# Will this change to a Trainium2 kernel pass its check?

The kernel runs 3 model parts in a row (ditl, mixerb, mamba370) on the 8 cores of one Trainium2 chip. It is written with Tile and Bass and kept as a source tree under src/, which a build step joins into one file. The check builds it, runs it in the instruction-level simulator with the race detector on, and compares the outputs with a reference. The source before the change passes.

## The change

~~~diff
--- a/src/common/exchange.py
+++ b/src/common/exchange.py
@@ -1,6 +1,6 @@
 BUFFER = {
     "mod_a": "mod_all_a", "mod_b": "mod_all_b",
-    "mix_b": "mix_all_b", "mix_a": "mix_all_a",
+    "att_b_0": "part_all_b_0", "att_b_1": "part_all_b_1", "att_a_0": "part_all_a_0", "att_a_1": "part_all_a_1",
     "h2_b": "h2_all_b", "root_b": "root_all_b", "h2_a": "h2_all_a", "root_a": "root_all_a",
     "part_b_0": "part_all_b_0", "part_b_1": "part_all_b_1", "part_a_0": "part_all_a_0", "part_a_1": "part_all_a_1",
     "y0_b": "y0_all_b", "y0_rest": "y0_rest_b", "y0_a": "y0_all_a",
@@ -28,9 +28,9 @@
     def scatter(self, name, mine):
         dims = " ".join("abcd"[: len(mine.shape) - 2])
         self._send(name, mine, rearrange=f"R p S {dims} -> S p R {dims}")
-    def scatter_parts(self, name):
+    def scatter_parts(self, name, mine=None):
         for half in ("_0", "_1"):
-            self.scatter(name + half, self.prog.sb(name + half))
+            self.scatter(name + half, self.prog.sb((mine or name) + half))
     def let_pass(self, buffer):
         nc = self.prog.nc
         nc.gpsimd.keepalive_nop([nc.gpsimd.lower_ap(self.prog.sb(buffer)[:])])
--- a/src/common/memory_map.py
+++ b/src/common/memory_map.py
@@ -59,7 +59,8 @@
 _put("w_q", [128, 8, 128], BF16, "boot", "qkv")
 _put("w_k", [128, 8, 128], BF16, "boot", "qkv")
 _put("w_v", [128, 8, 128], BF16, "boot", "qkv")
-_put("w_o", [128, 8, 1024], BF16, "boot", "proj")
+_put("w_o", [128, 1024], BF16, "boot", "attn")
+_at["next"] += 14_336
 _put("w_up", [128, 8, 512], BF16, "boot", "ffn")
 for _n in "01":
     _put("w_dn_" + _n, [128, 2, 1024], BF16, "boot", "sum0")
@@ -99,7 +100,7 @@
 for _h in "ba":
     _put("hid_" + _h, [128, 4, 256], BF16, "ffn", "sum0", at=_x - 8192 if _h == "b" else None)
     for _n in "01":
-        _put(f"part_{_h}_{_n}", [128, 8, 4, 32], BF16, "ffn", "sum1")
+        _put(f"part_{_h}_{_n}", [128, 8, 4, 32], BF16, "attn", "sum1")
 _put("rows_t", [1, 4, 768], BF16, "proj", "sum0", at=WORK)
 _put("w_up2", [128, 8, 512], BF16, "proj", "ffn", at=BUFFERS["hT"][0])
 _put("pre", [128, 4, 256], F32, "ffn", "ffn", at=BUFFERS["w_q"][0])
@@ -148,7 +149,6 @@
 _put("mod_all_a", [128, 8, 16], F32, "boot", "end", at=164_864)
 _put("mod_all_b", [128, 8, 32], F32, "boot", "end")
 for _h in "ba":
-    _put("mix_all_" + _h, [128, 8, 32], BF16, "boot", "end")
     _put("h2_all_" + _h, [128, 8, 8, 32], BF16, "boot", "sum1")
     for _n in "01":
         _put(f"part_all_{_h}_{_n}", [128, 8, 4, 32], BF16, "boot", "sum1")
--- a/src/common/mlp.py
+++ b/src/common/mlp.py
@@ -20,7 +20,7 @@
         made.append(act.up(nc.scalar.activation(hid[:, m, :], pre[:, m, :], ACTF.Gelu_apprx_tanh, bias=bias[:, m : m + 1])))
     return made
 def down_parts(prog, sec, w, hid, parts, made, groups, free=(), midway=None):
-    nc, pe, act, dve = prog.nc, prog.pe, prog.act, prog.dve
+    nc, pe, act, dve, copied = prog.nc, prog.pe, prog.act, prog.dve, {}
     last = hid.shape[1] - 1
     for m in range(last + 1):
         pe.after(made[m] if made else None)
@@ -41,10 +41,12 @@
             lane.after(ready)
             m_copy = lane.up(nc.vector.tensor_copy(dst, src) if lane is dve else nc.scalar.copy(dst, src))
             sec.free(m_copy, part)
+            copied[bank] = m_copy
             sec.hold(lane, prog.banks.pair(bank // 2))
             if midway and i == len(groups) // 2 - 1:
                 midway()
     sec.hold(pe, hid)
+    return copied
 def rows_of(w):
     return [w[:, m, :] for m in range(w.shape[1])]
 def add_up(prog, sec, out, parts, begun=False):
--- a/src/ditl/attention.py
+++ b/src/ditl/attention.py
@@ -1,5 +1,6 @@
 from concourse import mybir
 from src.common import idle
+from src.common.mlp import down_parts
 from src.ditl import mod, own, qkv
 from src.ditl.config import HALF, ROW_AT
 ALU, ACTF, BF16 = mybir.AluOpType, mybir.ActivationFunctionType, mybir.dt.bfloat16
@@ -7,6 +8,7 @@
 UNITS = [(qt, head) for half in (1, 0) for head in (0, 1) for qt in (2 * half, 2 * half + 1)]
 S_BANKS, ST_BANKS, O_BANKS = (0, 1, 2), (3, 4, 5), (6, 7)
 TURN_AT = 512
+PARTS = ((4, (0, 1)), (3, (2, 3)), (0, (4, 5)), (5, (6, 7)))
 def attend(prog):
     sb, pe, act, dve = prog.sb, prog.pe, prog.act, prog.dve
     with prog.section("attention") as sec:
@@ -29,6 +31,7 @@
         a.scale("b")
         a.exped[2] = mod.rest(prog, sec, a.exped[2])
         a.turn("b")
+        a.project("b")
         a.scores(5, 6, 7)
         a.rows(2)
         idle.keep_warm(prog, sec, ST_BANKS[0], 1)
@@ -40,8 +43,9 @@
         a.values(3)
         a.scale("a")
         a.turn("a")
+        a.project("a")
         queries = [a.queries(g) for g in range(4)]
-        sec.hold(pe, *queries, *prog.both("kz"), sb("val"), sb("ident"), sb("neg_max"), *prog.both("probT"), sb("mixed"))
+        sec.hold(pe, *queries, *prog.both("kz"), sb("val"), sb("ident"), sb("neg_max"), *prog.both("probT"), sb("mixed"), sb("w_o"))
         sec.hold(act, *queries, *prog.both("probT"), *prog.banks.pairs)
         sec.hold(dve, sb("stat2"), sb("neg_max"), sb("val"), sb("mixed"), sb("qz_a1"), *prog.banks.pairs)
 class Attention:
@@ -109,5 +113,10 @@
             inst = nc.tensor.transpose(out[:, i, :], sb("mixed")[:, i, :], sb("ident")[:])
         dve.after(pe.up(inst))
         self.sent = dve.up(nc.vector.tensor_copy(dest[:].rearrange("p (b r) t -> p b (r t)", b=2), out))
-        self.sec.free(self.sent, dest)
+    def project(self, half):
+        sb, sec = self.prog.sb, self.sec
+        mix = sb("mixT_" + half)[:].rearrange("p r t -> p (r t)").unsqueeze(1)
+        copied = down_parts(self.prog, sec, [sb("w_o")[:]], mix, self.prog.both("part_" + half), [self.sent], PARTS, free=(None, None, None, self.exped[2]))
+        self.max[3] = copied[0]
+        self.exped[1], self.exped[2], self.exped[3] = (copied[b] for b in (4, 5, 3))
 
--- a/src/ditl/loads.py
+++ b/src/ditl/loads.py
@@ -21,8 +21,8 @@
     mod, w = sb("w_mod_b"), ins["ditl_w_mod"]
     parts = [(mod[:, i : i + 1024], w[:, 2048 + i : 3072 + i]) for i in range(0, 4096, 1024)]
     down = ins["ditl_w_down"]
-    mats = [matrix(sb(n), ins["ditl_" + n][:, :], run=1024) for n in ("w_o", "w_up")]
-    return [(mod, parts)] + mats + [matrix(sb(f"w_dn_{i}"), down[256 * i : 256 * i + 256, :]) for i in range(2)]
+    out = [(mod, parts), (sb("w_o"), [(sb("w_o")[:], ins["ditl_w_o"][:, :])]), matrix(sb("w_up"), ins["ditl_w_up"][:, :], run=1024)]
+    return out + [matrix(sb(f"w_dn_{i}"), down[256 * i : 256 * i + 256, :], run=1024) for i in range(2)]
 def sliced(prog):
     sb, ins, pid = prog.sb, prog.ins, prog.rank["pool"]
     own = [(sb("xo")[32 * i : 32 * i + 32, :], ins["ditl_x"][bass.ds(pid * 32 + 256 * i, 32), :]) for i in range(2)]
@@ -31,5 +31,5 @@
     cores = ("core_a", "core_b", "hbm")
     out = {"ditl_" + n: (None, cores) for n in ("cond", "w_q", "w_k", "w_v", "w_up")}
     out |= {"ditl_" + n: (cores,) for n in ("b_q", "b_k", "b_v", "b_up")}
-    return out | {"ditl_w_mod": (cores, None), "ditl_w_down": (cores, None)}
+    return out | {"ditl_" + n: (cores, None) for n in ("w_mod", "w_o", "w_down")}
 
--- a/src/ditl/plan.py
+++ b/src/ditl/plan.py
@@ -12,7 +12,7 @@
     attention.attend(prog)
     prog.exchange.gather("mod_b", prog.sb("mod_mine_b"))
     for half in "ba":
-        prog.exchange.scatter("mix_" + half, prog.sb("mixT_" + half))
+        prog.exchange.scatter_parts("att_" + half, "part_" + half)
     mod.add_rest(prog)
     own.biases(prog)
 def project(prog):
--- a/src/ditl/proj.py
+++ b/src/ditl/proj.py
@@ -1,6 +1,7 @@
 from concourse import mybir
 from src.common import idle
 from src.common.elementwise import along
+from src.common.mlp import add_up
 from src.common.own_norm import center, deviation, squares
 from src.ditl import fold
 from src.ditl.config import EPS, FT, GATE1, OWN
@@ -15,7 +16,7 @@
         idle.keep_warm(prog, sec, WARM_BANK, 2)
         squares(prog, sec, sb("h2_b")[:], center(prog, sec, sb("h2_b"), sb("x1h_b"), SUM_BANK, rounded))
         complete(prog, sec, "b")
-        sec.hold(pe, sb("w_o"), sb("mix_all_b"), sb("b_o_row"), sb("ones_row"))
+        sec.hold(pe, sb("b_o_row"), sb("ones_row"))
         sec.hold(dve, sb("mod"), sb("xoT"))
 def second(prog):
     sb, pe, dve = prog.sb, prog.pe, prog.dve
@@ -31,24 +32,14 @@
         idle.keep_warm(prog, sec, WARM_BANK, 2)
         deviation(prog, sec, sb("root_a"), range(FT), EPS, SQUARE_BANK, squared, rooted)
         idle.keep_warm(prog, sec, WARM_BANK, 7)
-        sec.hold(pe, sb("w_o"), sb("mix_all_a"), sb("b_o_row"), sb("ones_row"))
+        sec.hold(pe, sb("b_o_row"), sb("ones_row"))
         sec.hold(dve, sb("mod"), sb("xoT"))
 def attend_out(prog, sec, half):
-    nc, pe, w, mix = prog.nc, prog.pe, prog.sb("w_o"), prog.sb("mix_all_" + half)
-    bias, ones = prog.sb("b_o_row"), prog.sb("ones_row")[0:1, 0:OWN]
+    nc, bias, ones = prog.nc, prog.sb("b_o_row"), prog.sb("ones_row")[0:1, 0:OWN]
+    outs = [prog.banks.f32(b)[:, 0 : 4 * OWN] for b in BANKS[half]]
     for i in range(FT):
-        out = prog.banks.f32(BANKS[half][i // 4])[:, i % 4 * OWN : (i % 4 + 1) * OWN]
-        nc.tensor.matmul(out, bias[:, i * 128 : (i + 1) * 128], ones, start=i % 4 == 0, stop=False, skip_group_check=True)
-    done = []
-    for b in range(2):
-        out = prog.banks.f32(BANKS[half][b])
-        for ft in range(4):
-            for s in range(FT):
-                f = (4 * b + ft) * 128
-                inst = nc.tensor.matmul(out[:, ft * OWN : (ft + 1) * OWN], w[:, s, f : f + 128], mix[:, s, :],
-                                        start=False, stop=s == FT - 1, skip_group_check=True)
-        done.append(pe.up(inst))
-    return done
+        nc.tensor.matmul(outs[i // 4][:, i % 4 * OWN : (i % 4 + 1) * OWN], bias[:, i * 128 : (i + 1) * 128], ones, start=i % 4 == 0, stop=False, skip_group_check=True)
+    return [add_up(prog, sec, out, [part], begun=True) for out, part in zip(outs, prog.both("part_all_" + half))]
 def own_of(half):
     return slice(OWN, 2 * OWN) if half == "b" else slice(0, OWN)
 def residual(prog, sec, half, done):
~~~

## Review

The diff adds a.project to the function attend and rewires self.max and self.exped entries to copies out of down_parts. Which banks do the scores steps use around those calls, and which waits do max and exped carry?

~~~text
$ cat -n src/ditl/attention.py | sed -n '1,80p'
1	from concourse import mybir
2	from src.common import idle
3	from src.ditl import mod, own, qkv
4	from src.ditl.config import HALF, ROW_AT
5	ALU, ACTF, BF16 = mybir.AluOpType, mybir.ActivationFunctionType, mybir.dt.bfloat16
6	X = mybir.AxisListType.X
7	UNITS = [(qt, head) for half in (1, 0) for head in (0, 1) for qt in (2 * half, 2 * half + 1)]
8	S_BANKS, ST_BANKS, O_BANKS = (0, 1, 2), (3, 4, 5), (6, 7)
9	TURN_AT = 512
10	def attend(prog):
11	    sb, pe, act, dve = prog.sb, prog.pe, prog.act, prog.dve
12	    with prog.section("attention") as sec:
13	        a = Attention(prog, sec)
14	        a.scores(0, 1, 2)
15	        v = [qkv.values(prog, sec, 0)]
16	        a.scores(3)
17	        a.rows(0)
18	        v.append(qkv.values(prog, sec, 1))
19	        a.exponentials(0)
20	        a.rows(1)
21	        v.append(qkv.values(prog, sec, 2))
22	        qkv.copy_values(prog, 0, v[1])
23	        a.exponentials(1)
24	        v.append(qkv.values(prog, sec, 3))
25	        a.ready = qkv.copy_values(prog, 1, v[3])
26	        a.scores(4)
27	        a.values(0)
28	        a.values(1)
29	        a.scale("b")
30	        a.exped[2] = mod.rest(prog, sec, a.exped[2])
31	        a.turn("b")
32	        a.scores(5, 6, 7)
33	        a.rows(2)
34	        idle.keep_warm(prog, sec, ST_BANKS[0], 1)
35	        a.exponentials(2)
36	        a.rows(3, dve)
37	        a.exponentials(3)
38	        own.turn(prog, sec, a.filled[3])
39	        a.values(2)
40	        a.values(3)
41	        a.scale("a")
42	        a.turn("a")
43	        queries = [a.queries(g) for g in range(4)]
44	        sec.hold(pe, *queries, *prog.both("kz"), sb("val"), sb("ident"), sb("neg_max"), *prog.both("probT"), sb("mixed"))
45	        sec.hold(act, *queries, *prog.both("probT"), *prog.banks.pairs)
46	        sec.hold(dve, sb("stat2"), sb("neg_max"), sb("val"), sb("mixed"), sb("qz_a1"), *prog.banks.pairs)
47	class Attention:
48	    def __init__(self, prog, sec):
49	        self.prog, self.sec = prog, sec
50	        self.max, self.filled, self.exped, self.valued = {}, {}, {}, {}
51	        self.tiles = 0
52	    def queries(self, group):
53	        return self.prog.sb(f"qz_{'ba'[group // 2]}{group % 2}")
54	    def scores(self, *units):
55	        prog, nc, sb, pe, dve = self.prog, self.prog.nc, self.prog.sb, self.prog.pe, self.prog.dve
56	        for u in units:
57	            (qt, head), out = UNITS[u], prog.banks.f32(S_BANKS[u % 3])
58	            pe.after(self.max.get(u - 3), self.filled.get((u - 3) // 2))
59	            m = pe.up(nc.tensor.matmul(out, self.queries(u // 2)[:, qt % 2 * 128 : (qt % 2 + 1) * 128], sb(f"kz_{head}")[:], start=True, stop=True))
60	            dve.after(m)
61	            self.max[u] = dve.up(nc.vector.tensor_reduce(sb("neg_max")[:, u : u + 1], out, X, ALU.max, negate=True))
62	    def rows(self, group, lane=None):
63	        prog, nc, sb, pe, lane = self.prog, self.prog.nc, self.prog.sb, self.prog.pe, lane or self.prog.act
64	        at, bank = ROW_AT[group % 2], prog.banks.f32(S_BANKS[(2 * group + 1) % 3])
65	        pe.after(self.max[2 * group + 1])
66	        for i in range(2):
67	            u = 2 * group + i
68	            inst = nc.tensor.matmul(bank[at : at + 1, i * 128 : (i + 1) * 128], sb("neg_max")[:, u : u + 1], sb("ident")[:], start=True, stop=True)
69	        lane.after(pe.up(inst))
70	        dst, src = self.queries(group)[at : at + 1, :], bank[at : at + 1, 0:HALF]
71	        self.filled[group] = lane.up(nc.scalar.copy(dst, src) if lane is prog.act else nc.vector.tensor_copy(dst, src))
72	    def exponentials(self, group):
73	        prog, nc, sb, pe, act, head = self.prog, self.prog.nc, self.prog.sb, self.prog.pe, self.prog.act, group % 2
74	        prob = sb(f"probT_{head}")
75	        pe.after(self.filled[group])
76	        for pair in range(2):
77	            n = self.tiles
78	            self.tiles += 1
79	            out = prog.banks.f32(ST_BANKS[n % 3])
80	            pe.after(self.exped.get(n - 3))
~~~

The printed part shows that scores use banks 0-2 through self.max, and ST tiles use banks 3-5 through self.exped. It does not show the banks of scale, values and turn. Which banks and waits do the remaining lines of the class use, before project reuses banks 4, 3, 0 and 5?

~~~text
$ cat -n src/ditl/attention.py | sed -n '80,114p'
80	            pe.after(self.exped.get(n - 3))
81	            for i in range(2):
82	                kt = 2 * pair + i
83	                inst = nc.tensor.matmul(out[:, i * HALF : (i + 1) * HALF], sb(f"kz_{head}")[:, kt * 128 : (kt + 1) * 128], self.queries(group)[:],
84	                                        start=True, stop=True)
85	            act.after(pe.up(inst), self.valued.get(group - 2))
86	            self.exped[n] = act.up(nc.scalar.activation(prob[:, 2 * pair : 2 * pair + 2, :].rearrange("p k q -> p (k q)"), out, ACTF.Exp))
87	    def values(self, group):
88	        prog, nc, sb, pe, head = self.prog, self.prog.nc, self.prog.sb, self.prog.pe, group % 2
89	        prob = sb(f"probT_{head}")
90	        pe.after(self.exped[2 * group + 1], self.ready, self.sent if group == 2 else None)
91	        for i in range(2):
92	            out = prog.banks.f32(O_BANKS[i])[:, head * 66 : head * 66 + 65]
93	            for kt in range(4):
94	                inst = nc.tensor.matmul(out, prob[:, kt, i * 128 : (i + 1) * 128], sb("val")[:, kt, head, 0:65], start=kt == 0, stop=kt == 3)
95	        self.valued[group] = pe.up(inst)
96	    def scale(self, half):
97	        prog, nc, sb, dve = self.prog, self.prog.nc, self.prog.sb, self.prog.dve
98	        out = prog.banks.wide(O_BANKS[0] // 2, 132).rearrange("p b (h e) -> p b h e", h=2)
99	        inv = sb("stat2")[:].rearrange("p (b h) -> p b h", b=2)
100	        dve.after(self.valued[1 if half == "b" else 3])
101	        dve.after(dve.up(nc.vector.reciprocal(inv, out[:, :, :, 64])))
102	        self.scaled = dve.up(nc.vector.tensor_tensor(sb("mixed")[:].rearrange("p b (h e) -> p b h e", h=2), out[:, :, :, 0:64],
103	                                                     inv.unsqueeze(3).to_broadcast([128, 2, 2, 64]), ALU.mult))
104	    def turn(self, half):
105	        prog, nc, sb, pe, dve = self.prog, self.prog.nc, self.prog.sb, self.prog.pe, self.prog.dve
106	        dest, out = sb("mixT_" + half), prog.banks.pair(O_BANKS[0] // 2)[:].bitcast(BF16).rearrange("p (b c) -> p b c", b=2)[:, :, TURN_AT : TURN_AT + 128]
107	        pe.after(self.scaled)
108	        for i in range(2):
109	            inst = nc.tensor.transpose(out[:, i, :], sb("mixed")[:, i, :], sb("ident")[:])
110	        dve.after(pe.up(inst))
111	        self.sent = dve.up(nc.vector.tensor_copy(dest[:].rearrange("p (b r) t -> p b (r t)", b=2), out))
112	        self.sec.free(self.sent, dest)
~~~

The same diff passes PARTS and free to down_parts with banks 4, 3, 0 and 5. Which banks does down_parts write per group, where does it wait on free, which lane copies each group, and how does add_up add the arrived parts?

~~~text
$ cat -n src/common/mlp.py | sed -n '1,75p'
1	from concourse import mybir
2	ALU, ACTF = mybir.AluOpType, mybir.ActivationFunctionType
3	N = 256
4	def up_gelu(prog, sec, w, tiles, hid, bias, banks, scale):
5	    nc, pe, dve = prog.nc, prog.pe, prog.dve
6	    outs, done = [prog.banks.f32(banks[m])[:, 0:N] for m in range(hid.shape[1])], []
7	    for m, out in enumerate(outs):
8	        for k, tile in enumerate(tiles):
9	            inst = nc.tensor.matmul(out, w[:, k, m * 128 : (m + 1) * 128], tile, start=k == 0, stop=k == len(tiles) - 1)
10	        done.append(pe.up(inst))
11	    sec.hold(pe, w)
12	    sec.hold(dve, *(prog.banks.pair(pair) for pair in sorted({b // 2 for b in banks})))
13	    return gelu_scaled(prog, outs, done, scale[0], scale[1], hid, bias)
14	def gelu_scaled(prog, outs, done, factor, pre, hid, bias, first=0):
15	    nc, act, dve = prog.nc, prog.act, prog.dve
16	    made = []
17	    for m, out in enumerate(outs, first):
18	        dve.after(done[m - first])
19	        act.after(dve.up(nc.vector.tensor_tensor(pre[:, m, :], out, factor, ALU.mult)))
20	        made.append(act.up(nc.scalar.activation(hid[:, m, :], pre[:, m, :], ACTF.Gelu_apprx_tanh, bias=bias[:, m : m + 1])))
21	    return made
22	def down_parts(prog, sec, w, hid, parts, made, groups, free=(), midway=None):
23	    nc, pe, act, dve = prog.nc, prog.pe, prog.act, prog.dve
24	    last = hid.shape[1] - 1
25	    for m in range(last + 1):
26	        pe.after(made[m] if made else None)
27	        for i, (bank, tiles) in enumerate(groups):
28	            if m == 0 and i < len(free):
29	                pe.after(free[i])
30	            out = prog.banks.f32(bank)
31	            for k, ft in enumerate(tiles):
32	                inst = nc.tensor.matmul(out[:, k * N : (k + 1) * N], w[m][:, ft * 128 : (ft + 1) * 128], hid[:, m, :],
33	                                        start=m == 0 and k == 0, stop=m == last, skip_group_check=True)
34	            if m < last:
35	                continue
36	            ready = pe.up(inst)
37	            src = out[:, 0 : len(tiles) * N].rearrange("p (f r t) -> p f r t", f=len(tiles), r=8)
38	            part, first = parts[tiles[0] // 4], tiles[0] % 4
39	            dst = part[:, :, first : first + len(tiles), :].rearrange("p r f t -> p f r t")
40	            lane = (dve, act)[bank % 2]
41	            lane.after(ready)
42	            m_copy = lane.up(nc.vector.tensor_copy(dst, src) if lane is dve else nc.scalar.copy(dst, src))
43	            sec.free(m_copy, part)
44	            sec.hold(lane, prog.banks.pair(bank // 2))
45	            if midway and i == len(groups) // 2 - 1:
46	                midway()
47	    sec.hold(pe, hid)
48	def rows_of(w):
49	    return [w[:, m, :] for m in range(w.shape[1])]
50	def add_up(prog, sec, out, parts, begun=False):
51	    nc, pe, at = prog.nc, prog.pe, 0
52	    for part in parts:
53	        view = part[:].rearrange("p s f t -> p s (f t)")
54	        n = view.shape[2]
55	        for s in range(8):
56	            inst = nc.tensor.matmul(out[:, at : at + n], prog.sb("ident")[:], view[:, s], start=s == 0 and not begun, stop=s == 7, skip_group_check=begun)
57	        at += n
58	        m = pe.up(inst)
59	        sec.free(m, part)
60	    sec.free(m, prog.sb("ident"))
61	    return m
~~~

Those lines show copies of banks 4 and 0 on dve and banks 3 and 5 on act, with the mark of bank 3 stored as exped[3] for tile 6; filled[2], a later act mark, covers it from exponentials(2) on (attention.py:75). Open hazard: idle.keep_warm at attention.py:34 targets bank 3 before tile 6. Does keep_warm write PSUM, and does it wait for anything?

~~~text
$ cat -n src/common/idle.py | sed -n '1,30p'
1	SETS = {"silu": "silu_and_others", "exp": "natural_log_exp_and_others", "gelu": "gelu_apprx_tanh_and_others"}
2	def table(prog, name):
3	    prog.nc.scalar.preload_act_table_set(SETS[name])
4	def keep_warm(prog, sec, bank, n):
5	    for _ in range(n):
6	        inst = prog.nc.tensor.matmul(prog.banks.f32(bank), prog.sb("zeros")[:, 0:128], prog.sb("zeros")[:], start=True, stop=True)
7	    sec.free(prog.pe.up(inst), prog.sb("zeros"), prog.banks.pair(bank // 2))
~~~

idle.py:6-7 shows that keep_warm writes its bank on PE and takes no wait of its own. Between project of b and line 34, the act mark that PE waits for in attention.py is filled[1] (line 58), older than project; what the lane adds is open. Where are the lane methods after and up, section hold and free, and mod.rest defined?

~~~text
$ grep -rnE 'def (after|up|hold|free|rest|both|section|sb|pair|f32|_send|settle|add_rest|turn|copy_values|values|let_pass|receive|gather)\(|^_put\(|_put\(f|^class |filled|exped\[' src
src/ditl/mod.py:26:def rest(prog, sec, free):
src/ditl/mod.py:49:def add_rest(prog):
src/ditl/own.py:6:def turn(prog, sec, free):
src/ditl/attention.py:30:        a.exped[2] = mod.rest(prog, sec, a.exped[2])
src/ditl/attention.py:38:        own.turn(prog, sec, a.filled[3])
src/ditl/attention.py:47:class Attention:
src/ditl/attention.py:50:        self.max, self.filled, self.exped, self.valued = {}, {}, {}, {}
src/ditl/attention.py:58:            pe.after(self.max.get(u - 3), self.filled.get((u - 3) // 2))
src/ditl/attention.py:71:        self.filled[group] = lane.up(nc.scalar.copy(dst, src) if lane is prog.act else nc.vector.tensor_copy(dst, src))
src/ditl/attention.py:75:        pe.after(self.filled[group])
src/ditl/attention.py:86:            self.exped[n] = act.up(nc.scalar.activation(prob[:, 2 * pair : 2 * pair + 2, :].rearrange("p k q -> p (k q)"), out, ACTF.Exp))
src/ditl/attention.py:87:    def values(self, group):
src/ditl/attention.py:90:        pe.after(self.exped[2 * group + 1], self.ready, self.sent if group == 2 else None)
src/ditl/attention.py:104:    def turn(self, half):
src/ditl/ffn.py:8:def both(prog, half):
src/ditl/ffn.py:11:def up(prog, half):
src/ditl/loads.py:19:def rest(prog):
src/ditl/qkv.py:57:def values(prog, sec, j):
src/ditl/qkv.py:66:def copy_values(prog, i, ready):
src/mixerb/channel_mix.py:11:    def up(m):
src/common/arena.py:16:class Arena:
src/common/banks.py:4:class Banks:
src/common/banks.py:7:    def pair(self, i):
src/common/banks.py:9:    def f32(self, bank):
src/common/stream.py:2:class Queue:
src/common/stream.py:8:class Stream:
src/common/lanes.py:2:class Lane:
src/common/lanes.py:6:    def up(self, inst):
src/common/lanes.py:10:    def after(self, *marks):
src/common/lanes.py:14:class Section:
src/common/lanes.py:23:    def free(self, mark, *tensors):
src/common/lanes.py:25:    def hold(self, lane, *tensors):
src/common/memory_map.py:20:_put("ident", [128, 128], BF16, "boot", "end", at=0)
src/common/memory_map.py:21:_put("zeros", [128, 512], BF16, "boot", "end")
src/common/memory_map.py:22:_put("steps", [128, 256], BF16, "boot", "end")
src/common/memory_map.py:23:_put("mask", [128, 128], BF16, "boot", "end")
src/common/memory_map.py:24:_put("ones", [128, 128], BF16, "boot", "end")
src/common/memory_map.py:25:_put("td_own", [128, 2, 3, 32], BF16, "boot", "sum1")
src/common/memory_map.py:26:_put("b_td_own", [1, 2, 32], BF16, "boot", "sum1")
src/common/memory_map.py:27:_put("b_v", [1, 128], BF16, "boot", "qkv")
(150 lines in all)
~~~

The grep placed Lane and Section in src/common/lanes.py, and mod.rest at src/ditl/mod.py:26. Does a Lane wait only for the marks it is handed, and does Section.free or hold add any wait between PE and act inside one section?

~~~text
$ cat -n src/common/lanes.py | sed -n '1,50p'
1	ENGINES = ("pe", "act", "dve", "pool")
2	class Lane:
3	    def __init__(self, tc, name, engine):
4	        self.name, self.eng, self.n = name, engine, 0
5	        self.sem = tc.alloc_semaphore("lane_" + name)
6	    def up(self, inst):
7	        inst.then_inc(self.sem, 1)
8	        self.n += 1
9	        return (self, self.n)
10	    def after(self, *marks):
11	        for m in marks:
12	            if m is not None:
13	                self.eng.wait_ge(m[0].sem, m[1])
14	class Section:
15	    def __init__(self, prog, name):
16	        self.prog, self.name, self.done, self.held = prog, name, {}, []
17	    def __enter__(self):
18	        for lane in self.prog.lanes:
19	            lane.n = 0
20	        self.guard = self.prog.tc.tile_critical(name=self.name, done=self.done)
21	        self.guard.__enter__()
22	        return self
23	    def free(self, mark, *tensors):
24	        self.done.setdefault((mark[0].sem, mark[1]), []).extend(t[:] for t in tensors)
25	    def hold(self, lane, *tensors):
26	        self.held.append((lane, tensors))
27	    def loaded(self, sem, count, *tensors):
28	        self.done.setdefault((sem, count), []).extend(t[:] for t in tensors)
29	    def __exit__(self, kind, value, trace):
30	        if kind is None:
31	            for lane, tensors in [h for h in self.held if h[0].n]:
32	                self.free((lane, lane.n), *tensors)
33	            for lane in self.prog.lanes:
34	                if lane.n:
35	                    self.done.setdefault((lane.sem, lane.n), [])
36	        return self.guard.__exit__(kind, value, trace)
37	def make_lanes(tc):
38	    nc = tc.nc
39	    return [Lane(tc, n, e) for n, e in zip(ENGINES, (nc.tensor, nc.scalar, nc.vector, nc.gpsimd))]
~~~

The same grep placed rest and add_rest in src/ditl/mod.py. On which lane is the bank of mod.rest read out, and which mark does it return for exped[2], the wait that project of b hands on for bank 5?

~~~text
$ cat -n src/ditl/mod.py | sed -n '22,62p'
22	    act.after(m)
23	    m = act.up(nc.scalar.copy(mine[:], ps[:, 0 : mine.shape[1]]))
24	    sec.free(m, mine, prog.banks.pair(BANK // 2))
25	    idle.table(prog, "exp")
26	def rest(prog, sec, free):
27	    nc, sb = prog.nc, prog.sb
28	    prog.pe.after(free)
29	    w, cond, mine, ps = sb("w_mod_b"), sb("cond"), sb("mod_mine_b"), prog.banks.f32(REST_BANK)
30	    for g in range(mine.shape[1]):
31	        inst = nc.tensor.matmul(ps[:, g : g + 1], w[:, g * 128 : (g + 1) * 128], cond[:], start=True, stop=True)
32	    m = prog.pe.up(inst)
33	    sec.free(m, w, cond)
34	    prog.act.after(m)
35	    m = prog.act.up(nc.scalar.copy(mine[:], ps[:, 0 : mine.shape[1]]))
36	    sec.free(m, mine)
37	    return m
38	def add_up(prog, sec, part):
39	    nc, sb, dve = prog.nc, prog.sb, prog.dve
40	    every, first = sb("mod_all_" + part), FIRST[part]
41	    out = sb("mod")[:, first : first + every.shape[2]]
42	    dve.after(dve.up(nc.vector.tensor_reduce(out, every[:].rearrange("p r g -> p g r"), X, ALU.add)))
43	    m = dve.up(nc.vector.tensor_tensor(out, out, sb("col_m")[:, first : first + every.shape[2]], ALU.add))
44	    sec.free(m, every, sb("col_m"), sb("mod"))
45	    return m
46	def first(prog):
47	    with prog.section("mod_a") as sec:
48	        project(prog, sec)
49	def add_rest(prog):
50	    with prog.section("mod_sum") as sec:
51	        add_up(prog, sec, "b")
52	def add_ones(prog):
53	    nc, col, pool = prog.nc, prog.sb("col_m"), prog.pool
54	    with prog.section("mod_ones") as sec:
55	        for c in (1, 4):
56	            m = pool.up(nc.gpsimd.tensor_scalar(col[:, 8 * c : 8 * c + 8], col[:, 8 * c : 8 * c + 8], 1.0, None, ALU.add))
57	        sec.free(m, col)
58	def view(prog):
59	    return prog.sb("mod")[:].rearrange("p (c t) -> p c t", c=6)
~~~

The diff puts w_o at 128 by 1024 until attn, adds 14,336 bytes of gap, and starts the part tiles at attn. Which offsets and lifetimes do the neighbours of the part tiles receive in src/common/memory_map.py?

~~~text
$ cat -n src/common/memory_map.py | sed -n '1,80p'
1	from concourse import mybir
2	ORDER = (
3	    "boot", "mod", "norm1", "qkv", "attn", "proj", "ffn", "fin",
4	    "tok0", "chan0", "sum0", "tok1", "chan1", "sum1",
5	    "min", "mixing", "mout", "msum", "end",
6	)
7	PHASE = {name: i for i, name in enumerate(ORDER)}
8	F32, BF16 = mybir.dt.float32, mybir.dt.bfloat16
9	SLAB = 212_000
10	BUFFERS = {}
11	_at = {"next": 0}
12	def _put(name, shape, dtype, born, dies, at=None):
13	    size = 4 if dtype == F32 else 2
14	    for d in shape[1:]:
15	        size *= d
16	    off = _at["next"] if at is None else at
17	    BUFFERS[name] = (off, shape, dtype, PHASE[born], PHASE[dies])
18	    _at["next"] = off + size + -size % 32
19	    return _at["next"]
20	_put("ident", [128, 128], BF16, "boot", "end", at=0)
21	_put("zeros", [128, 512], BF16, "boot", "end")
22	_put("steps", [128, 256], BF16, "boot", "end")
23	_put("mask", [128, 128], BF16, "boot", "end")
24	_put("ones", [128, 128], BF16, "boot", "end")
25	_put("td_own", [128, 2, 3, 32], BF16, "boot", "sum1")
26	_put("b_td_own", [1, 2, 32], BF16, "boot", "sum1")
27	_put("b_v", [1, 128], BF16, "boot", "qkv")
28	_put("one", [1, 1], F32, "boot", "end")
29	_put("rms_mine", [128, 32], F32, "sum1", "min")
30	_put("rate", [128, 4], F32, "sum1", "mixing")
31	_put("ones_row", [1, 512], BF16, "boot", "end")
32	_put("vec_a", [14, 128], BF16, "boot", "attn")
33	_put("vec_m", [48, 128], BF16, "boot", "mod")
34	_put("vec_b", [74, 128], BF16, "boot", "attn")
35	_put("col_a", [128, 14], F32, "boot", "end")
36	_put("col_m", [128, 48], F32, "boot", "qkv")
37	_put("col_b", [128, 74], F32, "boot", "end")
38	_put("eps", [128, 2], F32, "boot", "end")
39	_put("power", [128, 2], F32, "boot", "end")
40	_put("heads", [128, 12], BF16, "boot", "end")
41	_put("cond_in", [1, 128], BF16, "boot", "mod")
42	_put("cond", [128, 1], BF16, "mod", "mod")
43	_put("mod_mine_a", [128, 16], F32, "mod", "mod")
44	_put("mod_mine_b", [128, 32], F32, "mod", "mod")
45	_put("mod", [128, 48], F32, "norm1", "end")
46	_put("stat1", [128, 4, 20], F32, "norm1", "norm1")
47	_put("gated", [128, 8], F32, "norm1", "end")
48	_put("shift2", [128, 8], BF16, "proj", "proj")
49	_put("b_up", [128, 4], F32, "proj", "ffn")
50	_put("cen", [128, 8, 32], F32, "proj", "end")
51	_put("sq", [128, 8, 32], BF16, "proj", "end")
52	_put("root_b", [128, 32], F32, "proj", "end")
53	_put("root_a", [128, 32], F32, "proj", "end")
54	_put("stat2", [128, 4], F32, "attn", "attn")
55	_put("neg_max", [128, 8], BF16, "attn", "attn")
56	_put("b_q8", [128, 1], F32, "qkv", "qkv")
57	_put("w_mod_a", [128, 2048], BF16, "boot", "mod", at=11_776)
58	_put("w_mod_b", [128, 4096], BF16, "boot", "mod")
59	_put("w_q", [128, 8, 128], BF16, "boot", "qkv")
60	_put("w_k", [128, 8, 128], BF16, "boot", "qkv")
61	_put("w_v", [128, 8, 128], BF16, "boot", "qkv")
62	_put("w_o", [128, 8, 1024], BF16, "boot", "proj")
63	_put("w_up", [128, 8, 512], BF16, "boot", "ffn")
64	for _n in "01":
65	    _put("w_dn_" + _n, [128, 2, 1024], BF16, "boot", "sum0")
66	for _i in range(2):
67	    _put(f"g_t{_i}", [128, 768], BF16, "boot", "sum1")
68	    _put(f"b_t{_i}", [128, 768], BF16, "boot", "sum1")
69	    _put(f"tu{_i}", [128, 2, 384], BF16, "boot", "sum1")
70	    _put(f"td{_i}", [128, 3, 256], BF16, "boot", "sum1")
71	    _put(f"cu{_i}", [128, 6, 384], BF16, "boot", "sum1")
72	    _put(f"cd{_i}", [128, 3, 768], BF16, "boot", "sum1")
73	_put("w_in", [128, 8, 772], BF16, "boot", "min")
74	_put("w_om", [128, 2, 1024], BF16, "boot", "mout")
75	for _i in range(4):
76	    _x = _put(f"x{_i}", [128, 1024], BF16, "boot", "norm1", at=110_208 if _i == 0 else None)
77	_put("xh", [128, 4, 1024], BF16, "norm1", "norm1")
78	_put("hT", [128, 8, 512], BF16, "norm1", "qkv")
79	WORK = BUFFERS["hT"][0] + 8192
80	for _n in ("b0", "b1", "a0", "a1"):
~~~

The first part of the map reaches the boot tiles; the part tiles stand at lines 99 to 103 by the diff hunk. Who shares their bytes between the attn phase and sum1, and where do the receive buffers part_all lie?

~~~text
$ cat -n src/common/memory_map.py | sed -n '81,160p'
81	    _put("qz_" + _n, [128, 256], BF16, "boot", "attn")
82	for _n in "01":
83	    _put("kz_" + _n, [128, 512], BF16, "boot", "attn")
84	_put("val", [128, 4, 2, 66], BF16, "boot", "attn")
85	for _i in range(2):
86	    _put(f"probT_{_i}", [128, 4, 256], BF16, "attn", "attn")
87	_put("mixed", [128, 2, 128], BF16, "attn", "attn")
88	_at["next"] = WORK + 11_776
89	_put("xo", [64, 1024], BF16, "boot", "norm1")
90	_put("xoT", [128, 8, 64], F32, "norm1", "proj")
91	for _h in "ba":
92	    _put("mixT_" + _h, [128, 8, 32], BF16, "attn", "proj")
93	    _put("x1_" + _h, [128, 8, 32], F32, "proj", "sum1")
94	    _put("x1h_" + _h, [128, 8, 32], BF16, "proj", "proj")
95	    _put("h2_" + _h, [128, 8, 32], BF16, "proj", "ffn")
96	    _put("y0_" + _h, [128, 8, 32], BF16, "fin", "min")
97	_put("diag", [128, 18, 128], BF16, "boot", "mixing")
98	_put("ub", [128, 4, 260], BF16, "boot", "min")
99	for _h in "ba":
100	    _put("hid_" + _h, [128, 4, 256], BF16, "ffn", "sum0", at=_x - 8192 if _h == "b" else None)
101	    for _n in "01":
102	        _put(f"part_{_h}_{_n}", [128, 8, 4, 32], BF16, "ffn", "sum1")
103	_put("rows_t", [1, 4, 768], BF16, "proj", "sum0", at=WORK)
104	_put("w_up2", [128, 8, 512], BF16, "proj", "ffn", at=BUFFERS["hT"][0])
105	_put("pre", [128, 4, 256], F32, "ffn", "ffn", at=BUFFERS["w_q"][0])
106	_put("y0_rows_b", [128, 2, 1024], BF16, "fin", "tok1", at=BUFFERS["hT"][0])
107	_put("y0_rows_a", [128, 2, 1024], BF16, "fin", "end")
108	_put("ht", [128, 2, 768], BF16, "tok0", "tok1", at=BUFFERS["w_mod_a"][0])
109	_put("u", [128, 3, 768], BF16, "tok0", "sum1")
110	_put("tu_root", [128, 2, 384], BF16, "tok0", "tok1")
111	_put("x1b", [128, 6, 2, 132], BF16, "chan0", "chan1")
112	_put("hidm", [128, 3, 256], BF16, "chan0", "chan1")
113	_put("pre_m", [128, 3, 256], F32, "chan0", "chan1")
114	_put("mean_diag", [128, 2, 128], BF16, "chan0", "chan1")
115	_put("junk", [128, 2, 128], BF16, "chan0", "chan1")
116	_put("wsum", [128, 384], BF16, "fin", "chan1")
117	_put("stat4", [128, 6], F32, "chan0", "chan1")
118	_put("root16", [128, 2], BF16, "chan0", "chan1")
119	_put("b_ch", [128, 3], F32, "fin", "chan1")
120	_put("b_c16", [128, 6], BF16, "fin", "chan1")
121	_at["next"] = WORK + 6144
122	for _i in range(2):
123	    for _n, _f in (("0", 4), ("1", 2)):
124	        _put(f"partm{_i}_{_n}", [128, 8, _f, 32], BF16, f"chan{_i}", f"sum{_i}")
125	_put("x2_own", [128, 6, 32], BF16, "sum0", "sum1")
126	_put("y1", [128, 6, 32], BF16, "sum1", "end")
127	_put("y1_rows", [128, 2, 768], BF16, "min", "end", at=WORK + 3072)
128	_put("stat3", [128, 2, 20], F32, "tok0", "chan1", at=BUFFERS["stat1"][0])
129	_put("uc", [128, 4, 256], BF16, "min", "mixing", at=BUFFERS["w_o"][0])
130	_put("gu", [128, 2, 256], F32, "min", "min")
131	_put("sg", [128, 2, 256], BF16, "min", "mixing")
132	for _n in ("dt_pre", "dt_low", "dt", "neg_run"):
133	    _put(_n, [128, 2, 4], F32, "min", "mixing")
134	_put("a", [128, 2, 4], BF16, "min", "mixing")
135	_put("fade", [128, 4, 384], BF16, "min", "mixing")
136	_put("lf", [128, 4, 384], BF16, "mixing", "mixing")
137	_put("vdt", [128, 2, 256], BF16, "mixing", "mixing")
138	for _n in ("m2", "sqm"):
139	    _put(_n, [128, 2, 256], BF16, "mixing", "mout")
140	for _n, _f in (("0", 5), ("1", 4)):
141	    _put(f"partu_{_n}", [128, 8, _f, 32], BF16, "mout", "msum")
142	_put("rst2", [128, 32], F32, "msum", "msum")
143	_put("tmp2", [128, 8, 32], F32, "msum", "msum")
144	for _n in "01":
145	    _put("y2_" + _n, [128, 4, 32], BF16, "msum", "end")
146	for _n in "01":
147	    _put("y2_row_" + _n, [32, 512], BF16, "msum", "end")
148	_put("mod_all_a", [128, 8, 16], F32, "boot", "end", at=164_864)
149	_put("mod_all_b", [128, 8, 32], F32, "boot", "end")
150	for _h in "ba":
151	    _put("mix_all_" + _h, [128, 8, 32], BF16, "boot", "end")
152	    _put("h2_all_" + _h, [128, 8, 8, 32], BF16, "boot", "sum1")
153	    for _n in "01":
154	        _put(f"part_all_{_h}_{_n}", [128, 8, 4, 32], BF16, "boot", "sum1")
155	_put("y0_all_a", [128, 8, 8, 32], BF16, "boot", "end")
156	_put("y0_all_b", [128, 8, 6, 32], BF16, "boot", "end")
157	_put("y0_rest_b", [128, 8, 2, 32], BF16, "boot", "end")
158	_put("rms_all", [128, 8, 32], F32, "boot", "end")
159	for _n, _f, _g in (("0", 4, 5), ("1", 2, 4)):
160	    _put("partm_all_" + _n, [128, 8, _f, 32], BF16, "boot", "end")
~~~

lanes.py:10-13 waits only for marks passed; mod.rest's copy runs on act before project's. Offsets: x0 at 110,208 makes x3 end at 118,400; part_b_0 and part_b_1 span 112,256-116,352, part_a 118,400-122,496, on x and xh tiles that die in norm1. Two sends now share each part_all buffer: how does src/common/exchange.py order them?

~~~text
$ cat -n src/common/exchange.py | sed -n '1,70p'
1	BUFFER = {
2	    "mod_a": "mod_all_a", "mod_b": "mod_all_b",
3	    "mix_b": "mix_all_b", "mix_a": "mix_all_a",
4	    "h2_b": "h2_all_b", "root_b": "root_all_b", "h2_a": "h2_all_a", "root_a": "root_all_a",
5	    "part_b_0": "part_all_b_0", "part_b_1": "part_all_b_1", "part_a_0": "part_all_a_0", "part_a_1": "part_all_a_1",
6	    "y0_b": "y0_all_b", "y0_rest": "y0_rest_b", "y0_a": "y0_all_a",
7	    "partm0_0": "partm_all_0", "partm0_1": "partm_all_1", "x2": "x2_all",
8	    "partm1_0": "partm_all_0", "partm1_1": "partm_all_1", "y1": "y1_all",
9	    "rms": "rms_all", "partu_0": "partu_all_0", "partu_1": "partu_all_1",
10	    "y2_0": "y2_all_0", "y2_1": "y2_all_1",
11	}
12	class Exchange:
13	    def __init__(self, prog):
14	        self.prog = prog
15	        self.slot = {name: i for i, name in enumerate(BUFFER)}
16	    def open(self):
17	        outs = [self.prog.sb(name)[:] for name in dict.fromkeys(BUFFER.values())]
18	        return self.prog.tc.collective(replica_groups=[list(range(8))], sems=len(BUFFER), shared_outs=outs)
19	    def attach(self, handle):
20	        self.handle = handle
21	    def _send(self, name, mine, **pattern):
22	        sem, every = self.handle.sems[self.slot[name]], self.prog.sb(BUFFER[name])
23	        inc = self.handle.remote_dma_broadcast_einops(every[:], mine[:], remote_sem=sem, **pattern)
24	        self.handle.wait_inc(sem, inc, acquire=[every[:]])
25	    def gather(self, name, mine):
26	        dims = " ".join("abcd"[: len(mine.shape) - 1])
27	        self._send(name, mine, repeat=f"R p {dims} -> S p R {dims}")
28	    def scatter(self, name, mine):
29	        dims = " ".join("abcd"[: len(mine.shape) - 2])
30	        self._send(name, mine, rearrange=f"R p S {dims} -> S p R {dims}")
31	    def scatter_parts(self, name):
32	        for half in ("_0", "_1"):
33	            self.scatter(name + half, self.prog.sb(name + half))
34	    def let_pass(self, buffer):
35	        nc = self.prog.nc
36	        nc.gpsimd.keepalive_nop([nc.gpsimd.lower_ap(self.prog.sb(buffer)[:])])
37	    def settle(self, queue, loaded):
38	        engine = {"sp": self.prog.nc.sync}[queue]
39	        names = [name for name in dict.fromkeys(BUFFER.values()) if not name.startswith("y2")] + loaded
40	        engine.keepalive_nop([engine.lower_ap(self.prog.sb(name)[:]) for name in names])
~~~

exchange.py:15-24 gives each send name its own semaphore, so the two sends into one part_all buffer do not share a count. Which bank do mod.rest and own.turn use, and where do gather and scatter_parts stand in src/ditl?

~~~text
$ grep -rnE 'BANKS? *=|_BANK[S]?\b.*=|banks\.(f32|pair|wide)|scatter|gather|let_pass|down_parts|wait_ge|\.after\(' src/ditl
src/ditl/norm1.py:7:WARM_BANK, COLUMN_BANK = 4, 7
src/ditl/norm1.py:8:BANKS = range(4)
src/ditl/norm1.py:18:                act.after(root_and_shift(prog, s[j], EPS))
src/ditl/norm1.py:23:            dve.after(normed[j])
src/ditl/norm1.py:28:            pe.after(normed[j])
src/ditl/norm1.py:38:        sec.free(pe.up(inst), xh, sb("ident"), prog.banks.pair(0), prog.banks.pair(1))
src/ditl/proj.py:9:BANKS = {"b": (0, 1), "a": (4, 6)}
src/ditl/proj.py:10:SUM_BANK, SQUARE_BANK, WARM_BANK = 2, 3, 5
src/ditl/proj.py:40:        out = prog.banks.f32(BANKS[half][i // 4])[:, i % 4 * OWN : (i % 4 + 1) * OWN]
src/ditl/proj.py:44:        out = prog.banks.f32(BANKS[half][b])
src/ditl/proj.py:59:        att = prog.banks.f32(BANKS[half][b])[:, 0:128].rearrange("p (f t) -> p f t", f=4)
src/ditl/proj.py:60:        dve.after(done[b])
src/ditl/proj.py:61:        dve.after(dve.up(nc.vector.tensor_tensor(x1[:, tiles, :], att, along(mod[:, GATE1, tiles], OWN), ALU.mult)))
src/ditl/proj.py:63:    sec.hold(dve, *(prog.banks.pair(b // 2) for b in BANKS[half]))
src/ditl/plan.py:5:    prog.exchange.gather("mod_a", prog.sb("mod_mine_a"))
src/ditl/plan.py:13:    prog.exchange.gather("mod_b", prog.sb("mod_mine_b"))
src/ditl/plan.py:15:        prog.exchange.scatter("mix_" + half, prog.sb("mixT_" + half))
src/ditl/plan.py:21:    exchange.gather("h2_b", sb("h2_b"))
src/ditl/plan.py:24:        exchange.gather(name, sb(name))
src/ditl/plan.py:28:    exchange.scatter_parts("part_b")
src/ditl/plan.py:33:    exchange.gather("y0_b", sb("y0_b")[:, 0:6, :])
src/ditl/mod.py:4:BANK, COND_BANK = 6, 4
src/ditl/mod.py:5:REST_BANK = 5
src/ditl/mod.py:9:    w, cond, mine, ps = sb("w_mod_a"), sb("cond"), sb("mod_mine_a"), prog.banks.f32(BANK)
src/ditl/mod.py:11:    row, col = sb("cond_in"), prog.banks.f32(COND_BANK)[:, 0:1]
src/ditl/mod.py:14:    act.after(m)
src/ditl/mod.py:16:    sec.free(m, prog.banks.pair(COND_BANK // 2))
src/ditl/mod.py:17:    pe.after(m)
src/ditl/mod.py:22:    act.after(m)
src/ditl/mod.py:24:    sec.free(m, mine, prog.banks.pair(BANK // 2))
src/ditl/mod.py:28:    prog.pe.after(free)
src/ditl/mod.py:29:    w, cond, mine, ps = sb("w_mod_b"), sb("cond"), sb("mod_mine_b"), prog.banks.f32(REST_BANK)
src/ditl/mod.py:34:    prog.act.after(m)
src/ditl/mod.py:42:    dve.after(dve.up(nc.vector.tensor_reduce(out, every[:].rearrange("p r g -> p g r"), X, ALU.add)))
src/ditl/fold.py:5:BANK = 7
src/ditl/fold.py:20:    w, out, shift = sb("w_up"), prog.banks.f32(BANK)[:, 0:4], sb("shift2")
src/ditl/fold.py:26:    dve.after(m)
src/ditl/fold.py:28:    sec.free(m, sb("b_up"), sb("col_a"), prog.banks.pair(BANK // 2))
src/ditl/own.py:5:BANK = 2
src/ditl/own.py:9:    pe.after(free)
(90 lines in all)
~~~

REST_BANK is 5 (mod.py:5), read on act, and own.py:5 gives bank 2, outside project's banks 4, 3, 0 and 5. The part of the grep shown gave no line for qkv.values, which an earlier grep places at qkv.py:57. Which banks do values and copy_values leave in use before project of b?

~~~text
$ cat -n src/ditl/qkv.py | sed -n '1,78p'
1	from concourse import mybir
2	from src.common import idle
3	from src.ditl.mod import add_up, view
4	from src.ditl.config import B_K, B_Q, FT, HALF, QK_SCALE, SCALE1, SHIFT1
5	ALU, ACTF = mybir.AluOpType, mybir.ActivationFunctionType
6	Q_BANK, K_BANK, V_BANKS = 4, 5, (6, 7)
7	WARM_BANK = 7
8	ON_ACT = (2, 3, 7)
9	HEADS = (slice(0, 64), slice(64, 128))
10	def project(prog):
11	    nc, sb, banks = prog.nc, prog.sb, prog.banks
12	    pe, act, dve = prog.pe, prog.act, prog.dve
13	    hT, mod, col = sb("hT"), view(prog), sb("col_a")
14	    with prog.section("qkv") as sec:
15	        ready = add_up(prog, sec, "a")
16	        act.after(ready)
17	        dve.after(ready)
18	        made = []
19	        for ft in range(FT):
20	            src = banks.b16(ft // 2)[:, ft % 2 * 512 : (ft % 2 + 1) * 512]
21	            scale, shift = mod[:, SCALE1, ft : ft + 1], mod[:, SHIFT1, ft : ft + 1]
22	            if ft in ON_ACT:
23	                act.after(made[6] if ft == 7 else None)
24	                made.append(act.up(nc.scalar.activation(hT[:, ft, :], src, ACTF.Identity, bias=shift, scale=scale)))
25	            else:
26	                made.append(dve.up(nc.vector.tensor_scalar(hT[:, ft, :], src, scale, shift, ALU.mult, ALU.add)))
27	        sec.free(made[3], banks.pair(0))
28	        sec.free(made[1], banks.pair(0))
29	        sec.free(made[7], banks.pair(1))
30	        sec.free(made[5], banks.pair(1))
31	        idle.keep_warm(prog, sec, WARM_BANK, 2)
32	        q, k = banks.f32(Q_BANK), banks.f32(K_BANK)
33	        for ft in range(FT):
34	            pe.after(made[ft])
35	            nc.tensor.matmul(k, sb("w_k")[:, ft, :], hT[:, ft, :], start=ft == 0, stop=ft == FT - 1)
36	            inst = nc.tensor.matmul(q, sb("w_q")[:, ft, :], hT[:, ft, :], start=ft == 0, stop=ft == FT - 1)
37	        mq = pe.up(inst)
38	        sec.free(mq, sb("w_q"), sb("w_k"))
39	        for made_last in (made[6], made[7]):
40	            sec.free(made_last, hT)
41	        place(prog, sec, q, k, mq)
42	def place(prog, sec, q, k, ready):
43	    nc, sb, act, dve = prog.nc, prog.sb, prog.act, prog.dve
44	    kz, col, eighth = prog.both("kz"), sb("col_a"), sb("b_q8")
45	    act.after(act.up(nc.scalar.activation(eighth[:], col[:, B_Q : B_Q + 1], ACTF.Copy, scale=QK_SCALE)), ready)
46	    dve.after(ready)
47	    for head, rows in enumerate(HEADS):
48	        sec.free(act.up(nc.scalar.activation(kz[head][rows, :], k[rows, :], ACTF.Identity, bias=col[rows, B_K : B_K + 1])), kz[head])
49	        qz = sb(f"qz_b{head}")
50	        m_q = dve.up(nc.vector.tensor_scalar(qz[rows, :], q[rows, HALF:], col[rows, B_Q : B_Q + 1], QK_SCALE, ALU.add, ALU.mult))
51	        sec.free(m_q, qz)
52	    act.after(m_q)
53	    for head, rows in enumerate(HEADS):
54	        qz = sb(f"qz_a{head}")
55	        sec.free(act.up(nc.scalar.activation(qz[rows, :], q[rows, 0:HALF], ACTF.Identity, bias=eighth[rows, :], scale=QK_SCALE)), qz)
56	    sec.hold(act, prog.banks.pair(Q_BANK // 2), eighth, sb("mod"), col)
57	def values(prog, sec, j):
58	    nc, sb, pe = prog.nc, prog.sb, prog.pe
59	    hT, out = sb("hT"), prog.banks.f32(V_BANKS[j // 2])[:, j % 2 * 128 : (j % 2 + 1) * 128]
60	    nc.tensor.matmul(out, sb("ones_row")[0:1, 0:128], sb("b_v")[:], start=True, stop=False)
61	    for ft in range(FT):
62	        inst = nc.tensor.matmul(out, hT[:, ft, j * 128 : (j + 1) * 128], sb("w_v")[:, ft, :], start=False, stop=ft == FT - 1)
63	    m = pe.up(inst)
64	    sec.free(m, hT, sb("w_v"), sb("b_v"), sb("ones_row"))
65	    return m
66	def copy_values(prog, i, ready):
67	    dst, src = prog.sb("val")[:, 2 * i : 2 * i + 2, :, 0:64], prog.banks.f32(V_BANKS[i])[:, 0:256].rearrange("p (j h e) -> p j h e", j=2, h=2)
68	    prog.dve.after(ready)
69	    return prog.dve.up(prog.nc.vector.tensor_copy(dst, src))
70	def frame(prog):
71	    nc, sb, pool, kz, val = prog.nc, prog.sb, prog.pool, prog.both("kz"), prog.sb("val")
72	    with prog.section("frame") as sec:
73	        for head, rows in enumerate(reversed(HEADS)):
74	            for half in "ba":
75	                nc.gpsimd.memset(sb(f"qz_{half}{head}")[rows, :], 0.0)
76	            pool.after(pool.up(nc.gpsimd.memset(kz[head][rows, :], 0.0)))
77	            nc.gpsimd.memset(kz[head][rows.start : rows.start + 1, :], 1.0)
78	        m = pool.up(nc.gpsimd.memset(val[:, :, :, 64:65], 1.0))
~~~

qkv.py:6 and 59 show values on banks 6 and 7, read on dve (line 69), so it leaves nothing in project's banks. Bank 3 remains: its act copy in down_parts has no wait on PE before keep_warm writes it. Whether the two sends into each part_all buffer are fully ordered was not closed. Does the check report the bank 3 pair?

## Verdict

1. The change projects mixT inside attention through banks 4, 3, 0 and 5, and sends the parts through part_all. mlp.py:40-42 copies banks 4 and 0 on dve, 3 and 5 on act.
2. Bank 0: scores(6) waits max[3] = copied[0] (attention.py:58). Closed.
3. Bank 5: mod.rest's act copy (mod.py:35) is waited for through free; tile 5 waits copied[5] (attention.py:80). Closed. Bank 4: values(0) waited exped[1] (line 90); tile 4 waits copied[4]. Closed.
4. Memory: part_b spans 112,256-116,352 and part_a 118,400-122,496, on x and xh, dead after norm1; 2,048 + 14,336 = 16,384 keeps the offset of w_up; without mix_all the receive buffers from h2_all_b on move down. No overlap in the map read.
5. part_all takes two sends with separate semaphores (exchange.py:22-24). The second likely follows the h2 exchange (plan.py:21-28); not fully read, open, weighed low.
6. Bank 3 weighs most. Before, keep_warm (attention.py:34; idle.py:6) wrote it after values(1) had waited exped[3]. Now act copies bank 3 in project("b"), and copied[3] is covered by the wait for filled[2] in exponentials(2) (line 75) and waited for itself at tile 6, both after keep_warm. Between, PE waits exped[2], an earlier act mark, then max[2] to max[5] (dve) and filled[1], older. lanes.py:10-13 adds no other wait, and those dve marks wait on PE. The PE write and act read are unordered: data race.

Forecast: data race.

## The check

~~~text
tile_stack_ditl_mixerb_mamba370.py: 49 modules, 1928 lines
E   concourse.bass_interp.WorkerRaceCondition: Worker process crashed during simulation: 1 (exit code 1), 2 (exit code 1), 3 (exit code 1), 4 (exit code 1), 5 (exit code 1), 6 (exit code 1), 7 (exit code 1), 8 (exit code 1)
E   Worker 1 raised bass_rust.PsumBankConflict: PSUM bank conflict (core 0): PE WRITE(pair1) and the earlier Activation READ(pair1) both use PSUM bank 3, partitions 0-31, and nothing orders them: the earlier instruction is Activation instruction #38 and engine PE is only synchronized with Activation instructions through #37. Two engines may not access one 2048-byte PSUM bank within the same 32-partition quadrant at the same time, reads included and whether or not their bytes overlap (here partitions 0-127 on Activation and 0-127 on PE): the bank is one single-ported RAM per partition and the hardware does not arbitrate. On trn2 the NEFF runs to completion and NRT reports TRAINIUM_NC_ERROR_TYPE_PSUM_COLLISION (NRT_EXEC_COMPLETED_WITH_ERR, code 1004), a colliding read can return corrupted data and a colliding Activation or DVE write is mostly dropped; measured for every pairing of a PE write, an Activation read or write and a DVE read or write in one block, clean across quadrants and across banks. Order the two with a semaphore wait, or put them on different banks. (neuron-cc's schedul
E   Prior Instruction I-751 : ACT TensorCopy wait:S[stream_sp2]>=64 out=[dt.bfloat16@timed_kernel/part_b_0_185_set+64:[[1024, 128], [32, 2], [128, 8], [1, 32]]] in=[dt.float32@pair1_set+512:[[1024, 128], [1, 512]]]  update:S[lane_act]++1 layer=timed_kernel
E   Current Instruction I-780 :  PE Matmult out=[dt.float32@pair1_set+512:[[1024, 128], [1, 512]]] in=[dt.bfloat16@timed_kernel/zeros_95_set:[[512, 128], [1, 512]], dt.bfloat16@timed_kernel/zeros_95_set:[[512, 128], [1, 128]]] start_tensor_calc=True stop_tensor_calc=True tile_size=(128, 128) tile_position=(0, 0)  update:S[lane_pe]++1 layer=timed_kernel
E   Prior READ AP: PhysicalAccessPattern(ap=[[1024, 128], [1, 512]], offset=512, dtype=dt.float32, dynamic_ap_info=None, memref='pair1', memsetref='pair1_set', shape_register=None, bass_ap=None)
E   Current WRITE AP: PhysicalAccessPattern(ap=[[1024, 128], [1, 512]], offset=512, dtype=dt.float32, dynamic_ap_info=None, memref='pair1', memsetref='pair1_set', shape_register=None, bass_ap=None)
E   Prior Instruction Traceback:
E     File "test_sim_stack_ditl_mixerb_mamba370.py", line 1161, in test_tile_stack_ditl_mixerb_mamba370
E       _rtest()
E     File "test_sim_stack_ditl_mixerb_mamba370.py", line 867, in test_tile_stack_ditl_mixerb_mamba370
E       _ret = tile_stack_ditl_mixerb_mamba370_kernel(tc, ins, outs)
E     File "src/main.py:8, in tile_stack_ditl_mixerb_mamba370_kernel
E       schedule__run(tc, ins, outs)
E     File "src/schedule.py:27, in schedule__run
E       ditl_plan__attend(prog)
E     File "src/ditl/plan.py:12, in ditl_plan__attend
E       ditl_attention__attend(prog)
E     File "src/ditl/attention.py:34, in ditl_attention__attend
E       a.project("b")
E     File "src/ditl/attention.py:119, in project
E       copied = common_mlp__down_parts(self.prog, sec, [sb("w_o")[:]], mix, self.prog.both("part_" + half), [self.sent], ditl_attention__PARTS, free=(None, None, None, self.exped[2]))
E     File "src/common/mlp.py:42, in common_mlp__down_parts
E       m_copy = lane.up(nc.vector.tensor_copy(dst, src) if lane is dve else nc.scalar.copy(dst, src))
E   Current Instruction Traceback:
E     File "test_sim_stack_ditl_mixerb_mamba370.py", line 1161, in test_tile_stack_ditl_mixerb_mamba370
E       _rtest()
E     File "test_sim_stack_ditl_mixerb_mamba370.py", line 867, in test_tile_stack_ditl_mixerb_mamba370
E       _ret = tile_stack_ditl_mixerb_mamba370_kernel(tc, ins, outs)
E     File "src/main.py:8, in tile_stack_ditl_mixerb_mamba370_kernel
E       schedule__run(tc, ins, outs)
E     File "src/schedule.py:27, in schedule__run
E       ditl_plan__attend(prog)
E     File "src/ditl/plan.py:12, in ditl_plan__attend
E       ditl_attention__attend(prog)
E     File "src/ditl/attention.py:37, in ditl_attention__attend
E       common_idle__keep_warm(prog, sec, ditl_attention__ST_BANKS[0], 1)
E     File "src/common/idle.py:6, in common_idle__keep_warm
E       inst = prog.nc.tensor.matmul(prog.banks.f32(bank), prog.sb("zeros")[:, 0:128], prog.sb("zeros")[:], start=True, stop=True)
E   (The other workers' errors are in this exception's `raised`, and on stderr.)
1 failed
~~~

## Finding the cause

The check did report the bank 3 pair: the keep_warm matmul at attention.py:37 against the act copy from mlp.py:42, with PE synchronized with Activation only through #37 and the copy being #38. Does a PE wait on that copy, placed ahead of keep_warm, clear the check?

The message names a PE write of bank 3 (I-780, idle.py:6, called at attention.py:37) and an earlier Activation read of bank 3 (I-751, mlp.py:42, called by a.project("b") at attention.py:34). PARTS, which the change added, sends tiles 2 and 3 through bank 3, and mlp.py:40 puts its copy on act because 3 is odd. The mark is stored as exped[3], but PE waits for the later act mark filled[2] in exponentials(2) and for exped[3] itself at tile 6, both after keep_warm. Between the two, PE waits mod.rest's older act mark, the dve marks max[2] to max[5] and the older filled[1]; PE is therefore synchronized with Activation through #37, while the copy is #38. Before the change no copy of bank 3 stood between values(1), which waits exped[3], and keep_warm.

~~~diff
--- a/src/ditl/attention.py
+++ b/src/ditl/attention.py
@@ -34,6 +34,7 @@
         a.project("b")
         a.scores(5, 6, 7)
         a.rows(2)
+        pe.after(a.exped[3])
         idle.keep_warm(prog, sec, ST_BANKS[0], 1)
         a.exponentials(2)
         a.rows(3, dve)
~~~

The PE wait on copied[3] orders the act read of bank 3 before the keep_warm write, so this conflict should go. The act copy depends on PE work issued earlier, so the wait closes no cycle. The check likely passes; the shared part_all buffers remain the least examined risk.

~~~text
tile_stack_ditl_mixerb_mamba370.py: 49 modules, 1929 lines
Relative error of output 0 in the simulator: 2.447e-03
Relative error of output 1 in the simulator: 4.921e-03
Relative error of output 2 in the simulator: 6.466e-03
1 passed
~~~

## Why

In project("b") of src/ditl/attention.py, PARTS sends tiles 2 and 3 through PSUM bank 3, and down_parts (src/common/mlp.py:40-42) copies that bank out on act. The first PE wait that covers this copy, filled[2] in exponentials(2), stood after keep_warm, whose matmul (src/common/idle.py:6) writes bank 3. The failed run names this pair: the copy is Activation instruction #38, while PE was synchronized through #37. Adding pe.after(a.exped[3]) ahead of keep_warm was the single edit, and that run passed. In attend, keep_warm's write of bank 3 held where PE had already waited for act's last read of that bank, through values(1) in the old source and the added wait in the passing version, and failed where the first such wait came after it.

Read before the verdict: src/ditl/attention.py:1-80, src/ditl/attention.py:80-114, src/common/mlp.py:1-75, src/common/idle.py:1-30, src/common/lanes.py:1-50, src/ditl/mod.py:22-62, src/common/memory_map.py:1-80, src/common/memory_map.py:81-160, src/common/exchange.py:1-70, src/ditl/qkv.py:1-78.
